# Will this change to a Trainium2 kernel pass its check?

The kernel runs 3 model parts in a row (switch, bloom560, glmedge) on the 8 cores of one Trainium2 chip. It is written with Tile and Bass and kept as a source tree under src/, which a build step joins into one file. The check builds it, runs it in the instruction-level simulator with the race detector on, and compares the outputs with a reference. The source before the change passes.

## The change

~~~diff
--- a/src/bloom560/outproj.py
+++ b/src/bloom560/outproj.py
@@ -21,7 +21,7 @@
     return ticks
 def norm(k, ticks):
     nc, a, pe, v, s, dve, act = k.nc, k.a, k.pe, k.nc.vector, k.nc.scalar, k.dve, k.act
-    warm(k, 3, 12)
+    warm(k, 3, 8)
     for i, (lo, hi) in enumerate(HALVES):
         pe.wait(v, ticks[i])
         last = v.bn_stats(out=a.st2[:, i, :], in_=a.ps[:, lo:hi])
@@ -37,16 +37,16 @@
     dve.wait(nc.tensor, first)
     act.wait(nc.tensor, second)
     ready = {}
-    for odd, bank, eng in ((0, 2, v), (1, 7, s)):
-        zt = a.bank(bank, dtype=BF)
-        for t in range(odd, KT, 2):
-            last = nc.tensor.transpose(zt[:, 64 * (t - odd) : 64 * (t - odd) + 128], a.z3[:, t::KT], a.ident[:])
+    for tiles, bank, eng in (((1, 4, 7), 7, s), ((0, 2, 3, 5, 6), 2, v)):
+        zt = a.bank(bank, dtype=BF).rearrange("p (i t) -> p i t", t=128)
+        for i, t in enumerate(tiles):
+            last = nc.tensor.transpose(zt[:, i, :], a.z3[:, t::KT], a.ident[:])
         pe.wait(eng, pe(last))
-        for t in range(odd, KT, 2):
-            tile, out, g, b = zt[:, 64 * (t - odd) : 64 * (t - odd) + 128], a.h3t[:, t, :], a.gm2f[:, t : t + 1], a.bm2f[:, t : t + 1]
-            if odd:
-                ready[t] = act, act(s.activation(out, tile, ACTF.Identity, bias=b, scale=g))
+        for i, t in enumerate(tiles):
+            out, g, b = a.h3t[:, t, :], a.gm2f[:, t : t + 1], a.bm2f[:, t : t + 1]
+            if eng is s:
+                ready[t] = act, act(s.activation(out, zt[:, i, :], ACTF.Identity, bias=b, scale=g))
             else:
-                ready[t] = dve, dve(v.tensor_scalar(out, tile, g, b, op0=ALU.mult, op1=ALU.add))
+                ready[t] = dve, dve(v.tensor_scalar(out, zt[:, i, :], g, b, op0=ALU.mult, op1=ALU.add))
     return ready
 
--- a/src/bloom560/sections.py
+++ b/src/bloom560/sections.py
@@ -54,7 +54,7 @@
         outproj.begin(k)
         warm(k, 2, 7)
         ticks = outproj.project(k)
-        k.pe.wait(nc.sync, ticks[1])
+        k.pe.wait(nc.sync, ticks[-1])
         loaded = glm_load.load_gate_up(k) | {"g": gain}
         ready = outproj.norm(k, ticks)
         glm_front.own_rows(k)
--- a/src/common/kernel.py
+++ b/src/common/kernel.py
@@ -13,8 +13,9 @@
         self.act, self.dve = Counter(tc, "act", nc.scalar), Counter(tc, "dve", nc.vector)
         self.pid = nc.vector.partition_id()
         self.half = self.pid % 2
+        self.half_t = nc.tensor.partition_id() % 2
     def find_half(self):
-        self.half_t, self.half_s = self.nc.tensor.partition_id() % 2, self.nc.scalar.partition_id() % 2
+        self.half_s = self.nc.scalar.partition_id() % 2
     def find_index(self):
         self.pid_sp = self.nc.sync.partition_id()
         self.half_sp = self.pid_sp % 2
--- a/src/common/warm.py
+++ b/src/common/warm.py
@@ -3,13 +3,15 @@
     out = k.a.bank(bank) if isinstance(bank, int) else bank
     for _ in range(n):
         k.nc.tensor.matmul(out, k.a.zeros[:, 0:128], k.a.zeros[:], start=True, stop=True)
-def touch(k, pe="", act="", dve="", bank=7):
+def touch(k, pe="", act="", dve="", bank=7, spare=6):
     nc, column = k.nc, k.a.first_column
     for name in pe.split():
         nc.tensor.matmul(k.a.bank(bank)[0:1, 0:1], column(name), k.a.zeros[:, 0:1], start=True, stop=True)
-    for names, eng, c in ((act, nc.scalar, k.act), (dve, nc.vector, k.dve)):
-        for name in names.split():
-            last = eng.activation(column(name), k.a.zeros[:, 0:1], ACTF.Copy) if eng is nc.scalar else eng.memset(column(name), 0.0)
-        if names:
-            c.wait(eng, c(last))
+    for names, eng, c, row in ((act, nc.scalar, k.act, 0), (dve, nc.vector, k.dve, 32)):
+        cells = [column(name) for name in names.split()] + [k.a.bank(spare)[row : row + 1, 0:1]]
+        for cell in cells:
+            rows = slice(0, 128) if cell.shape[0] == 128 else slice(row, row + 1)
+            last = eng.activation(cell, k.a.zeros[rows, 0:1], ACTF.Copy) if eng is nc.scalar else eng.memset(cell, 0.0)
+        c.wait(eng, c(last))
+    return k.dve.n
 
--- a/src/glmedge/mlp.py
+++ b/src/glmedge/mlp.py
@@ -27,12 +27,14 @@
         k.pe.wait(nc.scalar, k.pe(last))
         ticks.append(act(nc.scalar.copy(a.x4[:, 4 * half : 4 * half + 4, :], out.rearrange("p (k r) -> p k r", k=4))))
     return ticks
-def gate_up(k, turned):
+def gate_up(k, turned, touched):
     nc, a, pe, v, s, dve, act = k.nc, k.a, k.pe, k.nc.vector, k.nc.scalar, k.dve, k.act
     hid = a.hid3[:].rearrange("p m t -> p (m t)")
     ticks = []
     for i, w in enumerate((a.w3g, a.w3u)):
         for first, n in ((0, 4), (4, 2)):
+            if first:
+                k.dve.wait(nc.tensor, touched)
             for m in range(first, first + n):
                 out = a.bank(3 + 2 * i + first // 4)[:, 128 * (m % 4) : 128 * (m % 4) + 128]
                 for t in range(KT):
--- a/src/glmedge/sections.py
+++ b/src/glmedge/sections.py
@@ -9,16 +9,16 @@
         dve="ps gate3 hid3 part3",
     ):
         k.nc.scalar.preload_act_table_set("silu_and_others")
-        touch(k, pe="w3g own3 y1b", act="x4 gate3 part3")
+        touched = touch(k, pe="w3g own3 y1b", act="x4 gate3 part3", spare=4)
         mlp.residual(k)
         warm(k, 3, 11)
         turned = mlp.turn(k)
         k.pe.wait(k.nc.sync, k.pe.n)
         warm(k, 3, 3)
-        mlp.down(k, mlp.gate_up(k, turned))
+        mlp.down(k, mlp.gate_up(k, turned, touched))
 def finish(k):
     with section(k, "glm_sum", pe="ps same16 parts3 zeros", act="ps zeros y2b", dve="ps y2b"):
-        touch(k, pe="same16", act="y2b")
+        touch(k, pe="same16", act="y2b", spare=4)
         warm(k, 3, 12)
         k.pe.wait(k.nc.sync, mlp.add_up(k))
 
--- a/src/switch/sections.py
+++ b/src/switch/sections.py
@@ -16,10 +16,10 @@
         pool=constants.ALL + " gx2 bx2 wext2 v1 mix1",
     ):
         nc.scalar.preload_act_table_set(LN_EXP)
+        k.find_half()
         first = constants.begin(k)
         k.pool.wait(nc.tensor, first)
-        warm(k, 3, 14)
-        k.find_half()
+        warm(k, 3, 10)
         got_x = front.load_x(k, 0)
         got_c = columns.direct(k, a.ga1, "switch_g_a", 6)
         got_w = qkv.load_w(k, (qkv.K,))
@@ -106,7 +106,7 @@
         outproj.begin(k)
         rest(k, "mix1")
         bloom_load.load_up(k, (0, 1))
-        touch(k, pe="wo1", act="sent", dve="h1", bank=6)
+        touch(k, pe="wo1", act="sent", dve="h1", bank=6, spare=5)
         ticks = outproj.project(k)
         outproj.select(k, ticks)
         finished(k, k.act, "sent")
~~~

## Review

The change edits touch, gate_up, outproj.norm, half_t and several banks. Which section names, declared tiles and order surround the calls of touch and outproj in src/bloom560/sections.py?

~~~text
$ cat -n src/bloom560/sections.py | sed -n '1,80p'
1	from src.bloom560 import attention, front, load, mlp, outproj, prepare
2	from src.common.kernel import ACTF
3	from src.common.norm import LN_EXP
4	from src.common.order import finished, section
5	from src.common.stream import rest
6	from src.common.warm import touch, warm
7	from src.glmedge import front as glm_front
8	from src.glmedge import load as glm_load
9	from src.glmedge import mlp as glm_mlp
10	from src.switch import combine
11	def begin(k):
12	    with section(
13	        k, "bloom_norm",
14	        pe="ps comb back_in ident z2 zeros",
15	        act="ps zeros y0b mv2 z2t",
16	        dve="y0b st2 mv2 z2 qa2 qb2 v2",
17	    ):
18	        touch(k, pe="comb", act="z2t", dve="y0b z2")
19	        k.act.wait(k.nc.scalar, k.act(k.nc.scalar.activation(k.a.y0b[:, 767:768], k.a.zeros[:, 0:1], ACTF.Copy)))
20	        front.norm(k, *combine.combine(k))
21	        finished(k, k.dve, "z2t", "ps")
22	        prepare.pad(k)
23	def attend(k):
24	    with section(
25	        k, "bloom_attention",
26	        pe="ps ident vrows wraw2 ba2 wext2 bx2 wqkv2 zall2_0 zall2_1 vt2 qa2 qb2 k2 p2 pt2 v2 nat2 zeros",
27	        act="ps zeros bias2 qa2 vt2 v2 s2 negm2 p2 pt2 mix2",
28	        dve="ps cols bias2 qb2 k2 alibi2 negm2 s2 pt2 rec2 nat2 mix2",
29	        pool="strip3",
30	    ):
31	        glm_front.constants(k)
32	        touch(k, pe="wqkv2", act="qa2 vt2 v2 p2", dve="k2 qb2 s2 mix2")
33	        biases = prepare.biases(k)
34	        warm(k, 3, 9)
35	        rest(k, "z2t")
36	        load.load_up(k, (6,))
37	        k.dve.wait(k.nc.sync, biases)
38	        load.load_up(k, (2, 7))
39	        load.load_row_biases(k)
40	        load.load_down(k, range(4))
41	        attention.attention(k, biases)
42	def feed(k):
43	    nc = k.nc
44	    with section(
45	        k, "bloom_mlp",
46	        pe="ps zeros ones brow2 ident y0b got2 wo2 z3 h3t hid2 y1b " + " ".join(f"wd2_{i}" for i in range(8)),
47	        act="ps zeros mv2 shift2 z3 h3t gm2f bm2f hid2 cols r3",
48	        dve="g3 g3f w3u",
49	    ):
50	        gain = glm_load.load_gain(k)
51	        touch(k, pe="wo2 wu2_0 wu2_3 wu2_6 wu2_2 wu2_7 wd2_0 wd2_1", act="hid2", dve="z3 h3t")
52	        rest(k, "mix2")
53	        late = load.load_down(k, range(4, 8))
54	        outproj.begin(k)
55	        warm(k, 2, 7)
56	        ticks = outproj.project(k)
57	        k.pe.wait(nc.sync, ticks[1])
58	        loaded = glm_load.load_gate_up(k) | {"g": gain}
59	        ready = outproj.norm(k, ticks)
60	        glm_front.own_rows(k)
61	        finished(k, k.dve, "own3")
62	        gelu = mlp.up(k, ready)
63	        finished(k, k.pe, *(f"wu2_{i}" for i in range(8)))
64	        k.pe.wait(nc.sync, k.pe.n)
65	        glm_load.load_down(k)
66	        nc.scalar.preload_act_table_set(LN_EXP)
67	        glm_mlp.fold(k, loaded, "gate", range(8))
68	        done = mlp.down(k, gelu, late)
69	        warm(k, 3, 10)
70	        glm_front.scale(k, *glm_front.round_rows(k, done))
71	        finished(k, k.dve, *"ps st2 mv2 shift2 z3 h3t gm2f bm2f junk3 r3 strip3 w3g z4".split())
72	        glm_mlp.fold(k, loaded, "up", range(8))
~~~

The change rewrites the transposes of outproj.norm and lets touch use a spare bank. What does src/bloom560/outproj.py write to each bank before norm, and what guards the reads?

~~~text
$ cat -n src/bloom560/outproj.py | sed -n '1,60p'
1	from src.bloom560.config import EPS, KT
2	from src.common.arena import BF
3	from src.common.kernel import ACTF, ALU
4	from src.common.warm import warm
5	HALVES = ((0, 512), (512, 1024))
6	def row_bias(k, i, lo, start=False):
7	    return k.nc.tensor.matmul(k.a.ps[:, lo : lo + 512], k.a.ones[0:1, :], k.a.brow2[0:1, i, lo : lo + 512], start=start, stop=False, skip_group_check=True)
8	def begin(k):
9	    nc, a = k.nc, k.a
10	    for lo, _ in HALVES:
11	        row_bias(k, 0, lo, start=True)
12	    for lo, hi, at in ((0, 512, 0), (512, 768, 512), (768, 1024, 0)):
13	        nc.tensor.matmul(a.ps[:, lo:hi], a.ident[:], a.y0b[:, at : at + hi - lo], start=False, stop=False, skip_group_check=True)
14	def project(k):
15	    nc, a = k.nc, k.a
16	    ticks = []
17	    for lo, hi in HALVES:
18	        for r in range(8):
19	            last = nc.tensor.matmul(a.ps[:, lo:hi], a.got2[:, r, :], a.wo2[:, r, lo:hi], start=False, stop=r == 7, skip_group_check=True)
20	        ticks.append(k.pe(last))
21	    return ticks
22	def norm(k, ticks):
23	    nc, a, pe, v, s, dve, act = k.nc, k.a, k.pe, k.nc.vector, k.nc.scalar, k.dve, k.act
24	    warm(k, 3, 12)
25	    for i, (lo, hi) in enumerate(HALVES):
26	        pe.wait(v, ticks[i])
27	        last = v.bn_stats(out=a.st2[:, i, :], in_=a.ps[:, lo:hi])
28	    dve.wait(v, dve(last))
29	    dve.wait(s, dve(v.bn_aggr(out=a.mv2[:], in_=a.st2[:, 0:2, :])))
30	    act.wait(s, act(s.activation(a.mv2[:, 1:2], a.mv2[:, 1:2], ACTF.Ln, bias=EPS)))
31	    rstd = act(s.activation(a.mv2[:, 1:2], a.mv2[:, 1:2], ACTF.Exp, scale=-0.5))
32	    act.wait(v, rstd)
33	    shift = dve(v.scalar_tensor_tensor(a.shift2[:], a.mv2[:, 0:1], -1.0, a.mv2[:, 1:2], op0=ALU.mult, op1=ALU.mult))
34	    first = dve(v.tensor_scalar(a.z3[:, 0:512], a.ps[:, 0:512], a.mv2[:, 0:1], a.mv2[:, 1:2], op0=ALU.subtract, op1=ALU.mult))
35	    dve.wait(s, shift)
36	    second = act(s.activation(a.z3[:, 512:1024], a.ps[:, 512:1024], ACTF.Identity, bias=a.shift2[:], scale=a.mv2[:, 1:2]))
37	    dve.wait(nc.tensor, first)
38	    act.wait(nc.tensor, second)
39	    ready = {}
40	    for odd, bank, eng in ((0, 2, v), (1, 7, s)):
41	        zt = a.bank(bank, dtype=BF)
42	        for t in range(odd, KT, 2):
43	            last = nc.tensor.transpose(zt[:, 64 * (t - odd) : 64 * (t - odd) + 128], a.z3[:, t::KT], a.ident[:])
44	        pe.wait(eng, pe(last))
45	        for t in range(odd, KT, 2):
46	            tile, out, g, b = zt[:, 64 * (t - odd) : 64 * (t - odd) + 128], a.h3t[:, t, :], a.gm2f[:, t : t + 1], a.bm2f[:, t : t + 1]
47	            if odd:
48	                ready[t] = act, act(s.activation(out, tile, ACTF.Identity, bias=b, scale=g))
49	            else:
50	                ready[t] = dve, dve(v.tensor_scalar(out, tile, g, b, op0=ALU.mult, op1=ALU.add))
51	    return ready
~~~

The lines show outproj.norm filling banks 2 and 7 with eight tiles before and after. Hazards to decide: spare cells in banks 4, 5 and 6 against matmuls, the order of ready, the missing ps in section lists, and half_t read early. What surrounds the two GLM touches?

~~~text
$ cat -n src/glmedge/sections.py | sed -n '1,40p'
1	from src.common.order import section
2	from src.common.warm import touch, warm
3	from src.glmedge import mlp
4	def feed(k):
5	    with section(
6	        k, "glm_mlp",
7	        pe="ps w3g w3u x4n x4 own3 y1b hid3 wd3 zeros ident",
8	        act="ps zeros gate3 part3 x4",
9	        dve="ps gate3 hid3 part3",
10	    ):
11	        k.nc.scalar.preload_act_table_set("silu_and_others")
12	        touch(k, pe="w3g own3 y1b", act="x4 gate3 part3")
13	        mlp.residual(k)
14	        warm(k, 3, 11)
15	        turned = mlp.turn(k)
16	        k.pe.wait(k.nc.sync, k.pe.n)
17	        warm(k, 3, 3)
18	        mlp.down(k, mlp.gate_up(k, turned))
19	def finish(k):
20	    with section(k, "glm_sum", pe="ps same16 parts3 zeros", act="ps zeros y2b", dve="ps y2b"):
21	        touch(k, pe="same16", act="y2b")
22	        warm(k, 3, 12)
23	        k.pe.wait(k.nc.sync, mlp.add_up(k))
~~~

The GLM sections give touch the spare bank 4 and call residual, turn, gate_up, down and add_up of src/glmedge/mlp.py. In which order do these write and read banks, and which waits stand on the tensor engine?

~~~text
$ cat -n src/glmedge/mlp.py | sed -n '1,80p'
1	from src.common.arena import BF
2	from src.common.kernel import ACTF, ALU
3	from src.glmedge.config import FT, KT
4	BANKS = (0, 1, 2, 7)
5	def fold(k, loaded, name, tiles):
6	    a, v, dve = k.a, k.nc.vector, k.dve
7	    if "g" in loaded:
8	        for ticket in loaded.pop("g"):
9	            v.wait_ge(*ticket)
10	        dve.wait(v, dve(v.tensor_copy(a.g3f[:], a.g3[:])))
11	    for ticket in loaded.pop(name, ()):
12	        v.wait_ge(*ticket)
13	    w = a.w3g if name == "gate" else a.w3u
14	    for t in tiles:
15	        last = v.tensor_scalar_mul(w[:, 0, t, :], w[:, 0, t, :], a.g3f[:, 0, t : t + 1])
16	    dve.wait(v, dve(last))
17	    for t in tiles:
18	        last = v.scalar_tensor_tensor(w[:, 0, t, :], w[:, 1, t, :], a.g3f[:, 1, t : t + 1], w[:, 0, t, :], op0=ALU.mult, op1=ALU.add)
19	    dve(last)
20	def turn(k):
21	    nc, a, act = k.nc, k.a, k.act
22	    ticks = []
23	    for half, bank in enumerate((5, 6)):
24	        out = a.bank(bank, dtype=BF)[:, 0:512]
25	        for t in range(4):
26	            last = nc.tensor.transpose(out[:, 128 * t : 128 * t + 128], a.x4n[:, 4 * half + t :: KT], a.ident[:])
27	        k.pe.wait(nc.scalar, k.pe(last))
28	        ticks.append(act(nc.scalar.copy(a.x4[:, 4 * half : 4 * half + 4, :], out.rearrange("p (k r) -> p k r", k=4))))
29	    return ticks
30	def gate_up(k, turned):
31	    nc, a, pe, v, s, dve, act = k.nc, k.a, k.pe, k.nc.vector, k.nc.scalar, k.dve, k.act
32	    hid = a.hid3[:].rearrange("p m t -> p (m t)")
33	    ticks = []
34	    for i, w in enumerate((a.w3g, a.w3u)):
35	        for first, n in ((0, 4), (4, 2)):
36	            for m in range(first, first + n):
37	                out = a.bank(3 + 2 * i + first // 4)[:, 128 * (m % 4) : 128 * (m % 4) + 128]
38	                for t in range(KT):
39	                    act.wait(nc.tensor, turned[i or t // 4])
40	                    last = nc.tensor.matmul(out, w[:, 0, t, 128 * m : 128 * m + 128], a.x4[:, t, :], start=t == 0, stop=t == KT - 1)
41	            tick = pe(last)
42	            pe.wait(v if i else s, tick)
43	            lo, hi = 128 * first, 128 * (first + n)
44	            if i == 0:
45	                gate = act(s.activation(a.gate3[:, lo:hi], a.bank(3 + first // 4)[:, 0 : hi - lo], ACTF.Silu))
46	            else:
47	                act.wait(v, gate)
48	                ticks.append(dve(v.tensor_tensor(hid[:, lo:hi], a.gate3[:, lo:hi], a.bank(5 + first // 4)[:, 0 : hi - lo], op=ALU.mult)))
49	    return ticks
50	def residual(k):
51	    a = k.a
52	    for n in range(4):
53	        k.nc.tensor.matmul(a.bank(BANKS[n]), a.own3[0:32, :], a.y1b[0:32, 512 * (n % 2) : 512 * (n % 2) + 512], start=True, stop=False)
54	def down(k, hid):
55	    nc, a, pe = k.nc, k.a, k.pe
56	    for n in range(4):
57	        for m in range(FT):
58	            k.dve.wait(nc.tensor, hid[m // 4])
59	            last = nc.tensor.matmul(a.bank(BANKS[n]), a.hid3[:, m, :], a.wd3[:, m, 512 * n : 512 * n + 512], start=False, stop=m == FT - 1)
60	        eng, c, copy = (nc.vector, k.dve, nc.vector.tensor_copy) if n % 2 else (nc.scalar, k.act, nc.scalar.copy)
61	        pe.wait(eng, pe(last))
62	        c(copy(a.part3[:, 512 * n : 512 * n + 512], a.bank(BANKS[n])))
63	def add_up(k):
64	    nc, a, pe = k.nc, k.a, k.pe
65	    for n in range(4):
66	        cols, out = slice(512 * n, 512 * n + 512), a.bank(BANKS[n])[0:16, :]
67	        tick = pe(nc.tensor.matmul(out, a.same16[:], a.parts3[:, cols], start=True, stop=True))
68	        eng, c, copy = (nc.vector, k.dve, nc.vector.tensor_copy) if n % 2 else (nc.scalar, k.act, nc.scalar.copy)
69	        pe.wait(eng, tick)
70	        c(copy(a.y2b[0:16, cols], out))
71	    return tick
~~~

The lines show PE waiting for turned (act) before x4 matmuls, and the change adds the wait for touched (dve) before bank 4. The change gives the touch of switch_dispatch in src/switch/sections.py the spare bank 5. Which section lists and calls surround the touches there?

~~~text
$ cat -n src/switch/sections.py | sed -n '81,160p'
81	        queries = qkv.queries(k, 0, first_q, on_act=True)
82	        k.dve.wait(nc.vector, sides)
83	        own = qkv.own(k, 0, queries)
84	        first_v = qkv.values(k, 0, qkv.project_v(k, 0, x, range(2, 4)), ones)
85	        keys.append(qkv.keys(k, 1, second_k, on_act=False))
86	        for ticket in got_b:
87	            nc.vector.wait_ge(*ticket)
88	        k.pool.wait(nc.vector, zeros)
89	        k.pool.wait(nc.scalar, zeros)
90	        k.pool.wait(nc.tensor, late)
91	        attention.Attention(k, x, ones, {0: [*keys, (k.dve, own)], 1: [(k.act, first_v)]}).run()
92	        warm(k, 0, 4)
93	def dispatch(k):
94	    a = k.a
95	    with section(
96	        k, "switch_dispatch",
97	        pe="ps ident selg compact xo got1 wo1 sel h1 rhl zeros below mown mexp ones mall blocks nrowb",
98	        act="ps zeros junk_s rr",
99	        dve="ps gown gownf mown rank sel pos16 selg gall mall mine mexp nrow nrowb cnt ncmax row16 same16 counti gm1 gm1f val compact count comb expand h1 rr rhl",
100	    ):
101	        route.sender(k)
102	        route.counts(k)
103	        finished(k, k.dve, "flag")
104	        constants.build_rows(k)
105	        k.dve(k.nc.vector.tensor_copy(a.gm1f[:], a.gm1[:]))
106	        outproj.begin(k)
107	        rest(k, "mix1")
108	        bloom_load.load_up(k, (0, 1))
109	        touch(k, pe="wo1", act="sent", dve="h1", bank=6)
110	        ticks = outproj.project(k)
111	        outproj.select(k, ticks)
112	        finished(k, k.act, "sent")
113	        finished(k, k.dve, "sent")
114	        route.turn(k, route.receiver(k))
115	def expert(k):
116	    nc, a = k.nc, k.a
117	    with section(
118	        k, "switch_experts",
119	        pe="ps sent_in compact hc w_e_gate w_e_up hid1 w_e_down expand eo zeros",
120	        act="ps zeros gm1f hc relu1 eo back wraw2 ga2f wqkv2",
121	        dve="ps gm1f hc relu1 hid1 eo back alibi2 slope2 ga2 gx2 gm2 bm2 ga2f gx2f gm2f bm2f wqkv2 wext2",
122	        pool="hid1 alibi2",
123	    ):
124	        touch(k, pe="compact", act="hc relu1", dve="hid1")
125	        warm(k, 5, 2)
126	        tail = k.pool(nc.gpsimd.memset(a.hid1[:, :, experts.SLOTS :], 0.0))
127	        rest(k, "sent")
128	        got_down = load.load_expert(k, "down")
129	        bloom_load.load_out_projection(k)
130	        bloom_load.load_up(k, (3, 4, 5))
131	        ready = experts.compaction(k)
132	        warm(k, 5, 3)
133	        aside = prepare.alongside(k)
134	        hid = experts.gate_up(k, ready, aside)
135	        for _ in aside:
136	            pass
137	        experts.expand(k, hid, experts.down(k, hid, tail, got_down))
~~~

The DVE list of switch_experts names ps. The change also moves the partition_id read for the tensor engine into the constructor of the kernel object. Which lines of src/ use half_t, half_s, half or pid, so that the moved partition read can be placed?

~~~text
$ grep -rnE 'half_t|half_s\b|k\.half\b|k\.pid|Kernel\(|tile_critical|\.pid\b' src
src/main.py:28:    k = Kernel(tc, ins, outs, arena)
src/switch/route.py:10:    st.load(a.gown, a.gown[:], src(g, k.pid_sp * 256, (2048, 4), (8, 32), (1, 8)))
src/switch/route.py:31:    dve.wait(v, dve(v.tensor_copy(a.mine[:], a.mall[:, :, bass.ds(k.pid, 1)].rearrange("p r c -> p (r c)"))))
src/switch/attention.py:46:        half = k.half_s if on_act else k.half
src/switch/load.py:16:    k.stream.load(k.a.xo, k.a.xo[:], src(k.ins["switch_x"], k.pid_sp * (32 * D), (256 * D, 4), (D, 32), (1, D)))
src/switch/load.py:20:    w = k.ins[f"switch_w_{name}"][bass.ds(k.pid_sp, 1), :, :].rearrange(order, p=128)
src/switch/qkv.py:14:    return k.a.w_raw[:, m, t, bass.ds(k.half_t * 64, 128)]
src/switch/qkv.py:36:    return k.dve(k.nc.vector.tensor_scalar_mul(k.a.qb1[:], k.a.qf1[:, bass.ds(k.half * 512, 512)], k.a.sides[:, 1:2]))
src/switch/qkv.py:51:    for head, at in ((0, k.half_s * 64), (1, 64 - k.half_s * 64)):
src/common/order.py:25:    with k.tc.tile_critical(name=name, done=done):
src/common/constants.py:50:    return k.dve(k.nc.vector.tensor_copy(k.a.sides[:], k.a.side[:, bass.ds(k.half, 2)]))
src/common/kernel.py:14:        self.pid = nc.vector.partition_id()
src/common/kernel.py:15:        self.half = self.pid % 2
src/common/kernel.py:17:        self.half_t, self.half_s = self.nc.tensor.partition_id() % 2, self.nc.scalar.partition_id() % 2
src/glmedge/front.py:12:    return k.dve(k.nc.vector.tensor_copy(k.a.own3[:], k.a.strip3[:, bass.ds(112 - k.pid * 16, 128)]))
~~~

The sections file shows outproj.begin before the dispatch touch and outproj.project after it. Which PSUM columns and banks do these functions of src/switch/outproj.py write, and after which waits?

~~~text
$ cat -n src/switch/outproj.py | sed -n '1,70p'
1	from src.common.arena import BF
2	from src.common.kernel import ACTF, ALU
3	from src.common.norm import mean_square
4	from src.common.warm import warm
5	from src.switch.config import D, EPS
6	WIDE = ((0, 512), (512, 768))
7	def begin(k):
8	    for lo, hi in WIDE:
9	        k.nc.tensor.matmul(k.a.ps[:, lo:hi], k.a.ident[:], k.a.xo[:, lo:hi], start=True, stop=False)
10	def project(k):
11	    nc, a = k.nc, k.a
12	    ticks = []
13	    for lo, hi in WIDE:
14	        for r in range(8):
15	            last = nc.tensor.matmul(a.ps[:, lo:hi], a.got1[:, r, :], a.wo1[:, r, lo:hi], start=False, stop=r == 7)
16	        ticks.append(k.pe(last))
17	    return ticks
18	def select(k, ticks):
19	    nc, a, pe, act, dve = k.nc, k.a, k.pe, k.act, k.dve
20	    v, s = nc.vector, nc.scalar
21	    pe.wait(s, ticks[0])
22	    squared = act(mean_square(nc, s, a.junk_s[:, 0:512], a.ps[:, 0:512], D, a.rr[:, 0:1]))
23	    act.wait(v, squared)
24	    cast = [dve(v.tensor_copy(a.h1[:, 0:512], a.ps[:, 0:512]))]
25	    pe.wait(v, ticks[1])
26	    cast.append(dve(v.tensor_copy(a.h1[:, 512:D], a.ps[:, 512:D])))
27	    dve.wait(s, cast[1])
28	    act.wait(v, act(mean_square(nc, s, a.junk_s[:, 512:D], a.ps[:, 512:D], D, a.rr[:, 1:2])))
29	    dve.wait(s, dve(v.tensor_scalar(a.rr[:, 0:1], a.rr[:, 0:1], a.rr[:, 1:2], EPS, op0=ALU.add, op1=ALU.add)))
30	    act.wait(s, act(s.activation(a.rr[:, 0:1], a.rr[:, 0:1], ACTF.Ln)))
31	    rstd = act(s.activation(a.rr[:, 0:1], a.rr[:, 0:1], ACTF.Exp, scale=-0.5))
32	    for (lo, hi), tick in zip(WIDE, cast):
33	        dve.wait(nc.tensor, tick)
34	        for h in range(2):
35	            last = nc.tensor.matmul(a.ps[:, 1024 * (h + 1) + lo : 1024 * (h + 1) + hi], a.sel[:, h, :], a.h1[:, lo:hi], start=True, stop=True)
36	    pe(last)
37	    act.wait(v, rstd)
38	    dve.wait(v, dve(v.tensor_copy(a.rhl[:, 0:1], a.rr[:, 0:1])))
39	    dve.wait(nc.tensor, dve(v.tensor_tensor(a.rhl[:, 1:2], a.rr[:, 0:1], a.rhl[:, 0:1], op=ALU.subtract)))
40	    for h in range(2):
41	        last = nc.tensor.matmul(a.bank(6)[:, 2 * h : 2 * h + 2], a.sel[:, h, :], a.rhl[:], start=True, stop=True)
42	    pe.wait(v, pe(last))
43	    copied = dve(v.tensor_copy(a.rr[:, 2:6], a.bank(6)[:, 0:4]))
44	    dve.wait(v, copied)
45	    dve.wait(nc.tensor, copied)
46	    warm(k, 6, 9)
47	    terms = a.rr[:, 2:6].rearrange("p (h t) -> p h t", t=2)
48	    scaled = dve(v.tensor_tensor(a.rr[:, 6:8], terms[:, :, 0], terms[:, :, 1], op=ALU.add))
49	    for eng, c, h in ((s, act, 0), (v, dve, 1)):
50	        dve.wait(eng, scaled)
51	        rows, scale = a.ps[:, 1024 * (h + 1) : 1024 * (h + 1) + D], a.rr[:, 6 + h : 7 + h]
52	        c(s.activation(a.sent[:, h, :], rows, ACTF.Copy, scale=scale) if eng is s else v.tensor_scalar_mul(a.sent[:, h, :], rows, scale))
~~~

The touch of switch_experts keeps the spare bank 6, and experts.gate_up of src/switch/experts.py follows it. Does the tensor engine wait for the spare cells of ACT and DVE in bank 6 before its first write there?

~~~text
$ cat -n src/switch/experts.py | sed -n '1,80p'
1	from src.common.kernel import ACTF, ALU, chain
2	from src.switch.config import FT, KT, SLOTS
3	from src.switch.outproj import WIDE
4	def compaction(k):
5	    nc, a, pe = k.nc, k.a, k.pe
6	    ticks = []
7	    for bank, tiles in ((2, (0, 1)), (3, (2, 3)), (4, (4,)), (7, (5,))):
8	        outs = {t: a.bank(bank)[:, 256 * (t % 2) : 256 * (t % 2) + SLOTS] for t in tiles}
9	        for t in tiles:
10	            last = chain(nc, outs[t], ((a.sent_in[:, h, t::KT], a.compact[:, h, 0:SLOTS]) for h in range(2)))
11	        on_act = bank in (2, 4)
12	        eng, c = (nc.scalar, k.act) if on_act else (nc.vector, k.dve)
13	        pe.wait(eng, pe(last))
14	        for t in tiles:
15	            scale = a.gm1f[:, t : t + 1]
16	            ins = nc.scalar.activation(a.hc[:, t, :], outs[t], ACTF.Copy, scale=scale) if on_act else nc.vector.tensor_scalar_mul(a.hc[:, t, :], outs[t], scale)
17	            ticks.append((c, c(ins)))
18	    return ticks
19	def gate_up(k, ready, aside):
20	    nc, a, pe, dve, v, s = k.nc, k.a, k.pe, k.dve, k.nc.vector, k.nc.scalar
21	    ticks = []
22	    for c, tick in ready:
23	        c.wait(nc.tensor, tick)
24	    for m in range(FT):
25	        out, cols = a.bank((5, 6, 4, 7)[m % 4]), slice(128 * m, 128 * m + 128)
26	        if m >= 4:
27	            dve.wait(nc.tensor, ticks[m - 4])
28	        chain(nc, out[:, 0:SLOTS], ((a.w_e_gate[:, t, cols], a.hc[:, t, :]) for t in range(KT)))
29	        tick = pe(chain(nc, out[:, 256 : 256 + SLOTS], ((a.w_e_up[:, t, cols], a.hc[:, t, :]) for t in range(KT))))
30	        pe.wait(s, tick)
31	        if m >= 2:
32	            dve.wait(s, ticks[m - 2])
33	        k.act.wait(v, k.act(s.activation(a.relu1[:, m % 2, :], out[:, 0:SLOTS], ACTF.Relu)))
34	        ticks.append(dve(v.tensor_tensor(a.hid1[:, m, 0:SLOTS], a.relu1[:, m % 2, :], out[:, 256 : 256 + SLOTS], op=ALU.mult)))
35	        next(aside, None)
36	    return ticks
37	def down(k, hid, zeros, got):
38	    nc, a, pe = k.nc, k.a, k.pe
39	    k.pool.wait(nc.tensor, zeros)
40	    done = []
41	    for (lo, hi), low, high in zip(WIDE, (2, 3), (4, 7)):
42	        first, second = a.bank(low)[:, 0 : hi - lo], a.bank(high)[:, 0 : hi - lo]
43	        for m in range(FT):
44	            k.dve.wait(nc.tensor, hid[m])
45	            if lo == 0 and m % 4 == 0:
46	                nc.tensor.wait_ge(*got[m // 4])
47	            last = nc.tensor.matmul(first, a.hid1[:, m, 0:128], a.w_e_down[:, m, lo:hi], start=m == 0, stop=m == FT - 1)
48	        pe.wait(nc.scalar, pe(last))
49	        done.append((k.act, k.act(nc.scalar.copy(a.eo[:, 0, lo:hi], first))))
50	        for m in range(FT):
51	            part = second[64 * (m % 2) : 64 * (m % 2) + 64, :]
52	            last = nc.tensor.matmul(part, a.hid1[:, m, 128:192], a.w_e_down[:, m, lo:hi], start=m < 2, stop=m >= FT - 2)
53	        pe.wait(nc.vector, pe(last))
54	        done.append((k.dve, k.dve(nc.vector.tensor_copy(a.eo[:, 1, lo:hi], second))))
55	    return done
56	def expand(k, hid, done):
57	    nc, a, pe, dve = k.nc, k.a, k.pe, k.dve
58	    dve.wait(nc.tensor, hid[FT - 1])
59	    for (lo, hi), ready, banks in zip(WIDE, (done[:2], done[2:]), ((5, 6), (3, 3))):
60	        for c, tick in ready:
61	            c.wait(nc.tensor, tick)
62	        for h in range(2):
63	            out = a.bank(banks[h])[:, (hi - lo) * h * (lo > 0) : (hi - lo) * (h * (lo > 0) + 1)]
64	            last = chain(nc, out, ((a.expand[:, s, h, :], a.eo[:, s, lo:hi]) for s in range(2)))
65	            if lo == 0:
66	                eng, c, copy = (nc.vector, dve, nc.vector.tensor_copy) if h else (nc.scalar, k.act, nc.scalar.copy)
67	                pe.wait(eng, pe(last))
68	                c(copy(a.back[:, h, lo:hi], out))
69	        if lo:
70	            pe.wait(nc.scalar, pe(last))
71	            k.act(nc.scalar.copy(a.back[:, :, lo:hi], a.bank(3).rearrange("p (h f) -> p h f", h=2)))
~~~

Open hazard: in experts.expand the DVE reads bank 6 last, and bloom_norm's touch lets ACT write bank 6; the dve list of switch_experts names ps. The Bloom sections call front.norm in bloom_norm. What do all lines of src/bloom560/front.py write to PSUM and wait for?

~~~text
$ grep -rnE . src/bloom560/front.py
1:from src.bloom560.config import EPS, KIN
2:from src.common.arena import BF
3:from src.common.kernel import ACTF, ALU
4:from src.common.warm import warm
5:def norm(k, first, rest):
6:    nc, a, v, s, dve, act = k.nc, k.a, k.nc.vector, k.nc.scalar, k.dve, k.act
7:    warm(k, 4, 9)
8:    first[0].wait(v, first[1])
9:    one = dve(v.bn_stats(out=a.st2[:, 0, :], in_=a.y0b[:, 0:256]))
10:    rest[0].wait(v, rest[1])
11:    v.bn_stats(out=a.st2[:, 1, :], in_=a.y0b[:, 256:768])
12:    dve.wait(v, one)
13:    dve.wait(v, dve(v.tensor_copy(a.st2[:, 2, :], a.st2[:, 0, :])))
14:    dve.wait(s, dve(v.bn_aggr(out=a.mv2[:], in_=a.st2[:, 0:3, :])))
15:    act.wait(s, act(s.activation(a.mv2[:, 1:2], a.mv2[:, 1:2], ACTF.Ln, bias=EPS)))
16:    act.wait(v, act(s.activation(a.mv2[:, 1:2], a.mv2[:, 1:2], ACTF.Exp, scale=-0.5)))
17:    dve.wait(nc.tensor, dve(v.tensor_scalar(a.z2[:], a.y0b[:], a.mv2[:, 0:1], a.mv2[:, 1:2], op0=ALU.subtract, op1=ALU.mult)))
18:    for i, (eng, counter, copy) in enumerate(((s, act, s.copy), (v, dve, v.tensor_copy))):
19:        zt = a.bank(2 + i, dtype=BF)[:, 0:384]
20:        for t in range(3):
21:            last = nc.tensor.transpose(zt[:, 128 * t : 128 * t + 128], a.z2[:, 3 * i + t :: KIN], a.ident[:])
22:        k.pe.wait(eng, k.pe(last))
23:        out = a.z2t[:, :, 3 * i : 3 * i + 3, :].rearrange("p c k j -> p k c j")
24:        counter(copy(out, zt.rearrange("p (k c j) -> p k c j", k=3, c=2)))
~~~

The grep showed Kernel built at src/main.py line 28. What surrounds that line in the setup?

~~~text
$ grep -rnE . src/main.py
1:from src import schedule
2:from src.common import constants
3:from src.common.arena import Arena
4:from src.common.kernel import Kernel
5:from src.bloom560 import plan as bloom_plan
6:from src.glmedge import plan as glm_plan
7:from src.switch import plan as switch_plan
8:PAIRS, ALL = ("core_a", "core_b"), ("core_a", "core_b", "hbm")
9:def input_shard_spec():
10:    return {
11:        "switch_w_q": (None, PAIRS),
12:        "switch_w_k": (None, PAIRS),
13:        "switch_w_v": (None, PAIRS),
14:        "switch_pos_bias": (PAIRS, None),
15:        "bloom560_w_q": (None, ALL),
16:        "bloom560_w_k": (None, ALL),
17:        "bloom560_w_v": (None, ALL),
18:        "bloom560_b_q": (ALL,),
19:        "bloom560_b_k": (ALL,),
20:        "bloom560_b_v": (ALL,),
21:        "bloom560_slope": (ALL,),
22:        "glmedge_w_gate": (None, ALL),
23:        "glmedge_w_up": (None, ALL),
24:        "glmedge_w_down": (ALL, None),
25:    }
26:def tile_stack_switch_bloom560_glmedge_kernel(tc, ins, outs):
27:    arena = Arena(tc, constants.PLAN, switch_plan.PLAN, switch_plan.ROUTE, switch_plan.FALLBACK, bloom_plan.PLAN, glm_plan.PLAN)
28:    k = Kernel(tc, ins, outs, arena)
29:    schedule.run(k)
~~~

The lines of src/main.py show that schedule.run orders all sections. What do the lines of src/schedule.py place between switch_experts and bloom_norm?

~~~text
$ grep -rnE . src/schedule.py
1:from src.bloom560 import sections as bloom
2:from src.common.exchange import Rows, blocks_to_rank0, exchange, on_rank0
3:from src.glmedge import sections as glm
4:from src.switch import sections as switch
5:from src.switch.fallback import fallback, read_flag
6:HEADS, ROWS = "R p S t -> S p R t", "R (S j) a f -> S (R j) a f"
7:def run(k):
8:    a = k.a
9:    y0, y1 = Rows(k, a.y0b, None, k.outs[0]), Rows(k, a.y1b, a.y1all, k.outs[1])
10:    with k.tc.manual_schedule():
11:        switch.attend(k)
12:        exchange(k, [(a.got1[:], a.mix1[:])], rearrange=HEADS)
13:        switch.dispatch(k)
14:        exchange(k, [(a.sent_in[:], a.sent[:])], rearrange=ROWS, sizes=dict(j=16))
15:        flag = read_flag(k)
16:        switch.expert(k)
17:        exchange(k, [(a.back_in[:], a.back[:])], rearrange=ROWS, sizes=dict(j=16))
18:        fallback(k, flag)
19:        bloom.begin(k)
20:        halves = enumerate((a.zall2_0, a.zall2_1))
21:        exchange(k, [(out[:].rearrange("p r k t -> p r (k t)"), a.z2t[:, c, :, :].rearrange("p k t -> p (k t)")) for c, out in halves], repeat="R p f -> S p R f")
22:        bloom.attend(k)
23:        y0.own()
24:        exchange(k, [(a.got2[:], a.mix2[:])], rearrange=HEADS)
25:        y0.send()
26:        bloom.feed(k)
27:        exchange(k, [(a.x4n[:], a.z4[1:32:2, :])], repeat="R j f -> S (R j) f")
28:        y1.send()
29:        glm.feed(k)
30:        on_rank0(k, lambda: (y0.store(range(4)), y1.own(), y1.store(range(2))))
31:        exchange(k, [(a.parts3[:], a.part3[:])], rearrange="R (S j) f -> S (R j) f", sizes=dict(j=16))
32:        glm.finish(k)
33:        on_rank0(k, lambda: y1.store(range(2, 4)))
34:        blocks_to_rank0(k, a.y2b, a.y2all, k.outs[2])
~~~

src/schedule.py puts an exchange and fallback between switch.expert and bloom.begin. Which engines and tensors do the lines of src/switch/fallback.py put there?

~~~text
$ grep -rnE . src/switch/fallback.py
1:import concourse.bass as bass
2:from src.common.arena import BF
3:from src.common.kernel import ACTF, ALU, chain
4:from src.switch.config import E, FT, KT
5:from src.switch.outproj import WIDE
6:def tokens(k):
7:    nc, a = k.nc, k.a
8:    nc.vector.tensor_scalar_mul(a.fh[:], a.h1[:], a.rr[:, 0:1])
9:    turned = a.bank(2, dtype=BF)[:, 0:768]
10:    for t in range(KT):
11:        nc.tensor.transpose(turned[:, 128 * t : 128 * t + 128], a.fh[:, t::KT], a.ident[:])
12:    for t in range(KT):
13:        nc.vector.tensor_scalar_mul(a.ft[:, t, :], turned[:, 128 * t : 128 * t + 128], a.gm1f[:, t : t + 1])
14:    nc.vector.memset(a.facc[:], 0.0)
15:def expert(k, e):
16:    nc, a, ins = k.nc, k.a, k.ins
17:    gate, up = (ins[f"switch_w_{name}"][bass.ds(e, 1), :, :].rearrange("e (p k) f -> p (e k) f", p=128) for name in ("gate", "up"))
18:    down = ins["switch_w_down"][bass.ds(e, 1), :, :].rearrange("e (k p) f -> p (e k) f", p=128)
19:    for m in range(FT):
20:        cols, out = slice(128 * m, 128 * m + 128), a.bank(3)
21:        nc.sync.dma_start(out=a.fw[:, 0, :, :], in_=gate[:, :, cols])
22:        nc.sync.dma_start(out=a.fw[:, 1, :, :], in_=up[:, :, cols])
23:        nc.sync.dma_start(out=a.fd[:], in_=down[:, m, :])
24:        for i in range(2):
25:            chain(nc, out[:, 128 * i : 128 * i + 128], ((a.fw[:, i, t, :], a.ft[:, t, :]) for t in range(KT)))
26:        nc.scalar.activation(a.frelu[:], out[:, 0:128], ACTF.Relu)
27:        nc.vector.tensor_tensor(a.fhid[:], a.frelu[:], out[:, 128:256], op=ALU.mult)
28:        for lo, hi in WIDE:
29:            nc.tensor.matmul(a.ps[:, 2048 + lo : 2048 + hi], a.fhid[:], a.fd[:, lo:hi], start=m == 0, stop=m == FT - 1)
30:    nc.vector.tensor_copy(a.fgate[:], a.gownf[:, bass.ds(e, 1)])
31:    for lo, hi in WIDE:
32:        nc.vector.scalar_tensor_tensor(a.facc[:, lo:hi], a.ps[:, 2048 + lo : 2048 + hi], a.fgate[:], a.facc[:, lo:hi], op0=ALU.mult, op1=ALU.add)
33:def add(k):
34:    nc, a = k.nc, k.a
35:    nc.vector.tensor_copy(a.fterm[:, 0, :], a.facc[:])
36:    nc.vector.tensor_tensor(a.fterm[:, 1, :], a.facc[:], a.fterm[:, 0, :], op=ALU.subtract)
37:    for i in range(2):
38:        for lo, hi in WIDE:
39:            nc.tensor.matmul(a.ps[:, lo:hi], a.ident[:], a.fterm[:, i, lo:hi], start=False, stop=i == 1, skip_group_check=True)
40:    nc.vector.memset(a.comb[:], 0.0)
(48 lines in all)
~~~

The printed fallback lines show PE, ACT and DVE code that uses ps. Does the changed kernel pass, with the bank 6 cells of bloom_norm and bloom_attention weighed as open hazards?

## Verdict

1. touch now writes one PSUM cell from ACT (row 0) and one from DVE (row 32), and always increments both counters; outproj.norm regroups its transposes; half_t moves.
2. glm_mlp, bank 4: touched orders the DVE cell before the tensor engine, turned (mlp.py line 39) the ACT cell. glm_sum uses bank 4 in neither warm nor add_up. Closed.
3. switch_dispatch, bank 5: outproj.py line 35 writes it after cast ticks, which follow the DVE touch and, through squared (lines 22 to 24), the ACT touch. Closed.
4. switch_experts, bank 6: gate_up lines 22 to 23 wait for ticks of both engines. Closed.
5. bloom_mlp, bank 6: norm waits for first and second before the transposes. The groups (1, 4, 7) and (0, 2, 3, 5, 6) cover eight tiles, and five tiles of 128 fit a bank. mlp.up was not read, open but small.
6. bloom_norm: no matmul of front.norm uses bank 6, but ACT writes it after the DVE read in experts.expand line 68; the dve list of switch_experts names ps. That listing likely orders this. Open, and the risk that weighs most.
7. bloom_attention: the projection banks were not seen; open.
8. half_t is read in the constructor like pid, likely harmless.
9. The open hazards are likely closed, so the result is a pass.

Forecast: passes.

## The check

~~~text
tile_stack_switch_bloom560_glmedge.py: 40 modules, 1702 lines
Relative error of output 0 in the simulator: 4.361e-03
Relative error of output 1 in the simulator: 7.084e-03
Relative error of output 2 in the simulator: 8.276e-03
1 passed
~~~

## What the pass rests on

The check printed 1 passed, which leaves the reason open. In glm_mlp the tensor engine writes bank 4, where the DVE touch cell also lies; mlp.py line 39 shows waits for act ticks there. Does the race detector report the pair when the dve wait on touched is taken out?

The wait on touched in glmedge gate_up orders the DVE memset of the cell at row 32 of bank 4 before the first matmul into bank 4. The wait on turned concerns ACT: mlp.turn copies on ACT after transposes, so no tick of DVE reaches the tensor engine in those lines. Without the wait, memset and matmul write the same bytes of ps unordered, and the race detector should stop the run with a RaceCondition on ps.

~~~diff
--- a/src/glmedge/mlp.py
+++ b/src/glmedge/mlp.py
@@ -33,8 +33,6 @@
     ticks = []
     for i, w in enumerate((a.w3g, a.w3u)):
         for first, n in ((0, 4), (4, 2)):
-            if first:
-                k.dve.wait(nc.tensor, touched)
             for m in range(first, first + n):
                 out = a.bank(3 + 2 * i + first // 4)[:, 128 * (m % 4) : 128 * (m % 4) + 128]
                 for t in range(KT):
~~~

~~~text
tile_stack_switch_bloom560_glmedge.py: 40 modules, 1700 lines
E   concourse.bass_interp.WorkerRaceCondition: Worker process crashed during simulation: 2 (exit code 1), 4 (exit code 1), 5 (exit code 1), 6 (exit code 1), 7 (exit code 1), 8 (exit code 1)
E   Worker 2 raised bass_rust.PsumBankConflict: PSUM bank conflict (core 1): PE WRITE(ps) and the earlier DVE WRITE(ps) both use PSUM bank 4, partitions 32-63, and nothing orders them: the earlier instruction is DVE instruction #285 and engine PE is only synchronized with DVE instructions through #268. Two engines may not access one 2048-byte PSUM bank within the same 32-partition quadrant at the same time, reads included and whether or not their bytes overlap (here partitions 32-32 on DVE and 0-127 on PE): the bank is one single-ported RAM per partition and the hardware does not arbitrate. On trn2 the NEFF runs to completion and NRT reports TRAINIUM_NC_ERROR_TYPE_PSUM_COLLISION (NRT_EXEC_COMPLETED_WITH_ERR, code 1004), a colliding read can return corrupted data and a colliding Activation or DVE write is mostly dropped; measured for every pairing of a PE write, an Activation read or write and a DVE read or write in one block, clean across quadrants and across banks. Order the two with a semaphore wait, or put them on different banks. (neuron-cc's scheduler fences such pairs, in a pas
E   Prior Instruction I-3439 : DVE Memset wait:S[load1]>=80 out=[dt.float32@ps_set+133120:[[4096, 1], [1, 1]]] mode=Const constant=0  update:S[dve]++1 layer=timed_kernel
E   Current Instruction I-3508 :  PE Matmult out=[dt.float32@ps_set+2048:[[4096, 128], [1, 128]]] in=[dt.bfloat16@timed_kernel/x4_248_set:[[1024, 128], [1, 128]], dt.bfloat16@timed_kernel/w3g_237_set+512:[[12288, 128], [1, 128]]] start_tensor_calc=True stop_tensor_calc=False tile_size=(128, 128) tile_position=(0, 0)  layer=timed_kernel
E   Prior WRITE AP: PhysicalAccessPattern(ap=[[4096, 1], [1, 1]], offset=133120, dtype=dt.float32, dynamic_ap_info=None, memref='ps', memsetref='ps_set', shape_register=None, bass_ap=None)
E   Current WRITE AP: PhysicalAccessPattern(ap=[[4096, 128], [1, 128]], offset=2048, dtype=dt.float32, dynamic_ap_info=None, memref='ps', memsetref='ps_set', shape_register=None, bass_ap=None)
E   Prior Instruction Traceback:
E     File "test_sim_stack_switch_bloom560_glmedge.py", line 1161, in test_tile_stack_switch_bloom560_glmedge
E       _rtest()
E     File "test_sim_stack_switch_bloom560_glmedge.py", line 867, in test_tile_stack_switch_bloom560_glmedge
E       _ret = tile_stack_switch_bloom560_glmedge_kernel(tc, ins, outs)
E     File "src/main.py:29, in tile_stack_switch_bloom560_glmedge_kernel
E       schedule__run(k)
E     File "src/schedule.py:29, in schedule__run
E       glmedge_sections__feed(k)
E     File "src/glmedge/sections.py:12, in glmedge_sections__feed
E       touched = common_warm__touch(k, pe="w3g own3 y1b", act="x4 gate3 part3", spare=4)
E     File "src/common/warm.py:14, in common_warm__touch
E       last = eng.activation(cell, k.a.zeros[rows, 0:1], common_kernel__ACTF.Copy) if eng is nc.scalar else eng.memset(cell, 0.0)
E   Current Instruction Traceback:
E     File "test_sim_stack_switch_bloom560_glmedge.py", line 1161, in test_tile_stack_switch_bloom560_glmedge
E       _rtest()
E     File "test_sim_stack_switch_bloom560_glmedge.py", line 867, in test_tile_stack_switch_bloom560_glmedge
E       _ret = tile_stack_switch_bloom560_glmedge_kernel(tc, ins, outs)
E     File "src/main.py:29, in tile_stack_switch_bloom560_glmedge_kernel
E       schedule__run(k)
E     File "src/schedule.py:29, in schedule__run
E       glmedge_sections__feed(k)
E     File "src/glmedge/sections.py:18, in glmedge_sections__feed
E       glmedge_mlp__down(k, glmedge_mlp__gate_up(k, turned, touched))
E     File "src/glmedge/mlp.py:40, in glmedge_mlp__gate_up
E       last = nc.tensor.matmul(out, w[:, 0, t, 128 * m : 128 * m + 128], a.x4[:, t, :], start=t == 0, stop=t == glmedge_config__KT - 1)
E   (The other workers' errors are in this exception's `raised`, and on stderr.)
1 failed
~~~

## Why

In src/glmedge/mlp.py, gate_up makes the tensor engine wait on the dve semaphore for touched before its first matmul into bank 4 of ps, where touch has DVE write a cell at row 32. With that wait the changed kernel passed. With only that wait removed, worker 2 raised PsumBankConflict for bank 4, partitions 32-63: PE was synchronized with DVE only through #268, and the memset was #285. These runs do not isolate what keeps the spare cells in banks 5 and 6, or those in bank 4 in glm_sum, safe.

To carry away: in gate_up of glm_mlp, PE and DVE accesses to one PSUM bank held with a semaphore wait between them, and a PE write failed once the wait after the DVE write of touch was removed.

Read before the verdict: src/bloom560/sections.py:1-80, src/bloom560/outproj.py:1-60, src/glmedge/sections.py:1-40, src/glmedge/mlp.py:1-80, src/switch/sections.py:81-160, src/switch/outproj.py:1-70, src/switch/experts.py:1-80.
